# Will this change to a Trainium2 kernel pass its check?

The kernel runs 3 model parts in a row (loftr, wavlm, wan) on the 8 cores of one Trainium2 chip. It is written with Tile and Bass and kept as a source tree under src/, which a build step joins into one file. The check builds it, runs it in the instruction-level simulator with the race detector on, and compares the outputs with a reference. The source before the change passes.

## The change

~~~diff
--- a/src/common/exchange.py
+++ b/src/common/exchange.py
@@ -5,8 +5,8 @@
         incs = [cc.remote_dma_broadcast_einops(dst, src, remote_sem=got, **how) for got, (dst, src) in zip(cc.sems, pairs)]
         for got, inc, (dst, _) in zip(cc.sems, incs, pairs):
             cc.wait_inc(got, inc, acquire=[dst])
-def gather(tc, *pairs, pattern=GATHER):
-    _sends(tc, pairs, repeat=pattern)
+def gather(tc, *pairs, pattern=GATHER, stream=None):
+    _sends(tc, pairs, stream=stream, repeat=pattern)
 def scatter(tc, *pairs, pattern=SCATTER):
     _sends(tc, pairs, rearrange=pattern)
 def quiet_gather(tc, dst, src, pattern, after):
--- a/src/common/norms.py
+++ b/src/common/norms.py
@@ -3,7 +3,7 @@
 ACT = mybir.ActivationFunctionType
 def over_tiles(ap, kt):
     return ap.unsqueeze(1).to_broadcast([ap.shape[0], kt, ap.shape[-1]])
-def center_and_scale(h, *, x, xb, ready, ones, banks, c, sq, rs, out, kt, n, eps):
+def center_and_scale(h, *, x, xb, ready, ones, banks, c, sq, rs, out, kt, n, eps, fill=lambda n: None, gaps=(3, 5)):
     nc, pe, act, dve = h.nc, h.pe, h.act, h.dve
     d = float(kt * 128)
     b0, b1 = (b[:, 0:n] for b in banks)
@@ -11,6 +11,7 @@
         ready(k)
         ins = nc.tensor.matmul(b0, lhsT=ones, rhs=xb[:, k, :], start=k == 0, stop=k == kt - 1)
     summed = pe.up(ins)
+    fill(gaps[0])
     dve.wait(pe, summed)
     centred = dve.up(nc.vector.scalar_tensor_tensor(c, over_tiles(b0, kt), -1.0 / d, x, ALU.mult, ALU.add))
     act.wait(dve, centred)
@@ -19,6 +20,7 @@
     for k in range(kt):
         ins = nc.tensor.matmul(b1, lhsT=ones, rhs=sq[:, k, :], start=k == 0, stop=k == kt - 1)
     act.wait(pe, pe.up(ins))
+    fill(gaps[1])
     scale = rsqrt(h, rs, b1, 1.0 / d, eps)
     dve.wait(act, scale)
     return dve.up(nc.vector.tensor_tensor(out, c, over_tiles(rs, kt), ALU.mult))
--- a/src/common/warm.py
+++ b/src/common/warm.py
@@ -3,4 +3,9 @@
     for _ in range(count):
         ins = h.nc.tensor.matmul(bank[:, :], lhsT=k["ident"][:, :], rhs=rhs, start=True, stop=True)
     return h.pe.up(ins)
+def filler(h, k, bank):
+    def fill(count):
+        if count:
+            warm(h, k, bank, count)
+    return fill
 
--- a/src/loftr/attend.py
+++ b/src/loftr/attend.py
@@ -1,20 +1,21 @@
 from concourse import mybir
-from src.loftr.config import HEADS, KT, N, NA, PAIRS
+from src.loftr.config import KT, N, NA
 ALU, ACT = mybir.AluOpType, mybir.ActivationFunctionType
 BF16 = mybir.dt.bfloat16
-def inside(h, k, t, q):
+def inside(h, k, t):
     nc, pe, dve = h.nc, h.pe, h.dve
-    pe.wait(dve, q)
     mask = k["causal"][:, :].unsqueeze(1).to_broadcast([N, 6, N])
     for part in range(2):
         bank = h.bank[4 + part]
-        for i in range(3):
-            p = part * 3 + i
-            ins = nc.tensor.matmul(
-                bank[0:N, i * 160 : (i + 1) * 160], lhsT=t["l_kT"][:, p, :], rhs=t["l_qbd"][:, p, :, :], start=True, stop=True
-            )
+        for i in range(6):
+            head = part * 6 + i
+            for name, cols in (("l_qa", slice(0, NA)), ("l_qb", slice(NA, N))):
+                ins = nc.tensor.matmul(
+                    bank[0:N, i * N + cols.start : i * N + cols.stop], lhsT=t["l_kT"][:, head // 2, :], rhs=t[name][:, head, cols],
+                    start=True, stop=True,
+                )
         dve.wait(pe, pe.up(ins))
-        out = t["l_sm"][:, part * 6 : part * 6 + 6, :]
+        out = t["l_sm"][:, part * 6 : part * 6 + 6, 0:N]
         have = dve.up(nc.vector.tensor_tensor(out, bank[0:N, 0:480].rearrange("p (a n) -> p a n", n=N), mask, ALU.mult))
     return have
 def before(h, k, t):
@@ -33,17 +34,11 @@
         bank = h.bank[2 + part]
         for i in range(6):
             head = part * 6 + i
-            pair, hh = divmod(head, 2)
             out = bank[:, i * 65 : (i + 1) * 65]
-            nc.tensor.matmul(out[0:N], lhsT=t["l_sm"][:, head, :], rhs=t["l_v1"][:, head, :], start=True, stop=False, skip_group_check=True)
-            nc.tensor.matmul(
-                out[0:NA], lhsT=t["l_qbd"][:, pair, hh, 0:NA], rhs=t["l_pab"][:, pair * 65 : pair * 65 + 65],
-                start=False, stop=False, skip_group_check=True,
-            )
-            ins = nc.tensor.matmul(
-                out[NA:N], lhsT=t["l_qbd"][:, pair, hh, NA:N], rhs=t["l_pab"][:, 390 + pair * 65 : 390 + pair * 65 + 65],
-                start=False, stop=True, skip_group_check=True,
-            )
+            pab = t["l_pab"][:, :].rearrange("p (b k e) -> p b k e", b=2, e=65)
+            nc.tensor.matmul(out, lhsT=t["l_sm"][:, head, :], rhs=t["l_v1"][:, head, :], start=True, stop=False)
+            nc.tensor.matmul(out, lhsT=t["l_qa"][:, head, :], rhs=pab[:, 0, head // 2, :], start=False, stop=False)
+            ins = nc.tensor.matmul(out, lhsT=t["l_qb"][:, head, :], rhs=pab[:, 1, head // 2, :], start=False, stop=True)
         dve.wait(pe, pe.up(ins))
         src = bank[0:N, 0:390].rearrange("p (a e) -> p a e", e=65)
         den = t["l_rs"][0:N, part * 6 : part * 6 + 6]
--- a/src/loftr/close.py
+++ b/src/loftr/close.py
@@ -1,5 +1,6 @@
 from concourse import mybir
 from src.common import matmul, norms
+from src.common.warm import filler
 from src.loftr.config import B_M, EPS, G_M, KT, N
 ALU, ACT = mybir.AluOpType, mybir.ActivationFunctionType
 BF16 = mybir.dt.bfloat16
@@ -12,12 +13,13 @@
     x1 = dve.up(nc.vector.tensor_tensor(t["l_x1"][:, :, :], h.bank[5][:, 0:480].rearrange("p (k n) -> p k n", n=N), t["l_xT"][:, :, :], ALU.add))
     act.wait(dve, x1)
     return x1, act.up(nc.scalar.copy(t["l_x1b"][:, :, :], t["l_x1"][:, :, :]))
-def second_norm(h, k, t, x1b):
+def second_norm(h, k, t, x1b, between):
     norms.center_and_scale(
         h, x=t["l_x1"][:, :, :], xb=t["l_x1b"], ready=lambda i: i or h.pe.wait(h.act, x1b), ones=k["ones"][:, :],
         banks=(h.bank[1], h.bank[2]), c=t["l_c"][:, :, :], sq=t["l_sq"][:, :, :], rs=t["l_rs"][:, :],
-        out=t["l_n"][:, :, :], kt=KT, n=N, eps=EPS,
+        out=t["l_n"][:, :, :], kt=KT, n=N, eps=EPS, fill=filler(h, k, h.bank[3]), gaps=(3, 0),
     )
+    between()
     return norms.gain_and_bias(h, x=t["l_n"], out=t["l_h"], gain=k["vecs"][:, G_M : G_M + KT], bias=k["vecs"][:, B_M : B_M + KT], kt=KT)
 def feed_forward(h, k, t, have):
     nc, pe, act, dve = h.nc, h.pe, h.act, h.dve
--- a/src/loftr/front.py
+++ b/src/loftr/front.py
@@ -55,10 +55,9 @@
     act.wait(dve, low)
     up = act.up(nc.scalar.activation(e[:, :], e[:, :], ACT.Exp))
     dve.wait(act, up)
-    for rows, out in outs:
-        shape = dict(n=N)
-        z = bank[rows, 0:480].rearrange("p (k n) -> p k n", **shape)
-        x = e[rows, :].rearrange("p (k n) -> p k n", **shape)
+    for rows, out, cols in outs:
+        z = bank[rows, 0:480].rearrange("p (k n) -> p k n", n=N)[:, :, cols]
+        x = e[rows, :].rearrange("p (k n) -> p k n", n=N)[:, :, cols]
         ins = nc.vector.scalar_tensor_tensor(out, z, 1.0, x, ALU.add, ALU.max)
     return dve.up(ins)
 def _weights(h, s, name):
@@ -75,7 +74,7 @@
     matmul.bias_cols(nc, h.bank[3][:, 0:480], t["l_bias"][0:6, 1, :], k["pick80"], 6, N)
     keys = pe.up(matmul.weight_cols(nc, h.bank[3], t["l_wk"], hT, range(KT), 6, N, wait=_weights(h, s, "k")))
     vals = pe.up(matmul.token_rows(nc, h.bank[4:6], hT, t["l_wv"], t["l_bv"], k["ones"], KT, N, 384, wait=_weights(h, s, "v")))
-    kT = feature_map(h, h.bank[3], keys, t["l_e1"], [(slice(0, 128), t["l_kT"][:, :, :])])
+    kT = feature_map(h, h.bank[3], keys, t["l_e1"], [(slice(0, 128), t["l_kT"][:, :, :], slice(0, N))])
     act.wait(pe, vals)
     for part in range(2):
         src = h.bank[4 + part][0:N, 0:384].rearrange("p (a b) -> p a b", b=64)
@@ -85,10 +84,12 @@
     nc, pe = h.nc, h.pe
     matmul.bias_cols(nc, h.bank[6][:, 0:480], t["l_bias"][0:6, 0, :], k["pick80"], 6, N)
     qs = pe.up(matmul.weight_cols(nc, h.bank[6], t["l_wq"], t["l_h"], range(KT), 6, N))
-    return feature_map(
-        h, h.bank[6], qs, t["l_e2"],
-        [(slice(0, 64), t["l_qbd"][0:64, :, 0, :]), (slice(64, 128), t["l_qbd"][64:128, :, 1, :])],
-    )
+    outs = []
+    for half in range(2):
+        rows = slice(half * 64, half * 64 + 64)
+        for name, cols in (("l_qa", slice(0, NA)), ("l_qb", slice(NA, N))):
+            outs.append((rows, t[name][rows, half : 12 : 2, cols], cols))
+    return feature_map(h, h.bank[6], qs, t["l_e2"], outs)
 def states(h, k, t, kT, v1):
     nc, pe, act, dve = h.nc, h.pe, h.act, h.dve
     pe.wait(dve, kT)
--- a/src/loftr/layer.py
+++ b/src/loftr/layer.py
@@ -2,12 +2,15 @@
 from src.common.warm import warm
 from src.common.lanes import GELU, LN_EXP
 from src.loftr import attend, close, front
+from src.wan import crosskv
 def _names(t, *names):
     return [t["l_" + n] for n in names]
 def opening(h, s, k, t, ins):
     nc = h.nc
     with h.section("loftr_front", [*s.ring, s.small, s.rows]):
-        nc.gpsimd.memset(t["l_qbd"][:, :, :, :], 0.0)
+        nc.gpsimd.memset(t["l_qa"][:, :, :], 0.0)
+        nc.gpsimd.memset(t["l_qb"][:, :, :], 0.0)
+        nc.gpsimd.memset(t["l_sm"][:, :, 80:128], 0.0)
         zeroed = h.pool.up(nc.gpsimd.memset(t["l_v1"][:, :, :], 1.0))
         front.loads(h, s, k, t, ins)
         h.table(LN_EXP)
@@ -33,30 +36,38 @@
         h.dve.holds(*_names(t, "xT", "c", "sq", "rs", "n", "h", "kT", "e1", "v1", "send"), *used)
         h.dve.holds(*(k[n] for n in ("ident", "ones", "vecs")))
         h.act.holds(*_names(t, "c", "sq", "e1", "v1", "knat", "send", "n", "h"), k["vecs"], *used)
-        h.pool.holds(t["l_qbd"], *(k[n] for n in ("flip", "swap", "causal", "pick80", "pick64", "earlier", "every", "percore", "cols", "table", "eye")))
+        h.pool.holds(*_names(t, "qa", "qb", "sm"), *(k[n] for n in ("flip", "swap", "causal", "pick80", "pick64", "earlier", "every", "percore", "cols", "table", "eye")))
+def queries(h, k, t):
+    with h.section("loftr_queries"):
+        front.queries(h, k, t)
+        warm(h, k, h.bank[3], 4)
+        h.pe.holds(*_names(t, "wq", "h", "bias"), k["ident"], k["pick80"], h.bank[6], h.bank[3])
+        h.act.holds(t["l_e2"])
+        h.dve.holds(*_names(t, "e2", "qa", "qb"), h.bank[6])
 def inside(h, k, t):
     with h.section("loftr_inside"):
-        attend.inside(h, k, t, front.queries(h, k, t))
-        vectors.turn(h, k["vecs"], t["l_vrows"], 12, 24, k["ident"], h.bank[7])
-        warm(h, k, h.bank[3], 4)
-        h.pe.holds(*_names(t, "kT", "qbd", "vrows", "wq", "h", "bias"), k["ident"], k["pick80"], *h.bank[3:8])
-        h.act.holds(t["l_e2"])
-        h.dve.holds(*_names(t, "sm", "e2", "qbd"), k["causal"], k["vecs"], *h.bank[4:8])
+        attend.inside(h, k, t)
+        vectors.turn(h, k["vecs"], t["l_vrows"], 12, 24, k["ident"], h.bank[6])
+        h.pe.holds(*_names(t, "kT", "qa", "qb", "vrows"), k["ident"], *h.bank[4:7])
+        h.dve.holds(t["l_sm"], k["causal"], k["vecs"], *h.bank[4:7])
 def prefix(h, k, t):
     with h.section("loftr_prefix"):
         attend.before(h, k, t)
-        warm(h, k, h.bank[7], 10)
-        h.pe.holds(t["l_got"], k["earlier"], k["every"], k["ident"], *h.bank[0:2], h.bank[7])
+        h.pe.holds(t["l_got"], k["earlier"], k["every"], *h.bank[0:2])
         h.act.holds(t["l_pre"], h.bank[0])
         h.dve.holds(t["l_pre"], h.bank[1])
-def closing(h, k, t):
+def closing(h, k, t, n):
     with h.section("loftr_close"):
+        counts = []
+        banks = [h.bank[3], h.bank[4]]
         mixed = attend.mix(h, k, t)
         x1, x1b = close.project(h, k, t, mixed)
-        have = close.second_norm(h, k, t, x1b)
+        have = close.second_norm(h, k, t, x1b, lambda: counts.extend(crosskv.project(h, k, n, banks)))
         h.table(GELU)
+        crosskv.store(h, n, banks, counts)
+        h.pe.holds(n["n_memT"], n["n_wckv"], n["n_bckv"], at=counts[1])
         y = close.feed_forward(h, k, t, have)
-        h.pe.holds(*_names(t, "sm", "v1", "qbd", "pab", "mix", "mixT", "x1b", "sq", "h", "hid", "wo", "wup", "wdown", "bias"), *h.bank)
+        h.pe.holds(*_names(t, "sm", "v1", "qa", "qb", "pab", "mix", "mixT", "x1b", "sq", "h", "hid", "wo", "wup", "wdown", "bias"), *h.bank)
         h.pe.holds(*(k[n] for n in ("ident", "ones", "pick80")))
         h.dve.holds(*_names(t, "rs", "mix", "x1", "xT", "c", "sq", "n", "h", "y"), k["vecs"], *h.bank)
         h.act.holds(*_names(t, "mixT", "x1", "x1b", "c", "sq", "hid", "n", "h"), k["vecs"], *h.bank)
--- a/src/loftr/plan.py
+++ b/src/loftr/plan.py
@@ -19,14 +19,15 @@
     ("l_kT", [128, 6, 80], BF16, "AC", 9472),
     ("l_e1", [128, 480], F32, "AC", 10432),
     ("l_e2", [128, 480], F32, "AC", 12352),
-    ("l_qbd", [128, 6, 2, 80], BF16, "AC", 14272),
+    ("l_qa", [128, 12, 128], BF16, "WM", 0),
+    ("l_qb", [128, 12, 128], BF16, "WM", 3072),
     ("l_v1", [80, 12, 65], BF16, "AC", 16192),
     ("l_knat", [80, 768], BF16, "AC", 17760),
     ("l_send", [128, 780], BF16, "AC", 19296),
     ("l_got", [128, 780], BF16, "AC", 26496),
     ("l_pre", [128, 780], BF16, "AC", 28064),
     ("l_pab", [128, 780], BF16, "AC", 29632),
-    ("l_sm", [80, 12, 80], BF16, "AC", 33344),
+    ("l_sm", [80, 12, 128], BF16, "WM", 6144),
     ("l_x1", [128, 6, 80], F32, "AC", 36864),
     ("l_mix", [80, 768], BF16, "AC", 10432),
     ("l_mixT", [128, 6, 80], BF16, "AC", 12352),
--- a/src/schedule.py
+++ b/src/schedule.py
@@ -37,23 +37,24 @@
         loftr_front.later_loads(s, l, ins, ("o",))
     wavlm.zeros(h, k, w)
     exchange.scatter(tc, (l["l_got"][:, :], l["l_send"][:, :]), pattern=exchange.ROWS)
-    loftr.inside(h, k, l)
-    wan.mem_columns(h, k, n)
+    loftr.queries(h, k, l)
     with h.section("small_wavlm", [s.late]):
         wavlm_loads.small_loads(h, s.late, nc.scalar, k, w, ins)
     loftr.prefix(h, k, l)
     exchange.scatter(tc, (l["l_pab"][:, :], l["l_pre"][:, :]), pattern=exchange.ROWS)
-    wan.cross_project(h, k, n)
+    loftr.inside(h, k, l)
+    wan.mem_columns(h, k, n)
     with h.section("small_wan", [s.late]):
         wan_loads.vector_rows(h, s.late, nc.scalar, k["rows2"], ins)
     with s.block(h, "stream_wavlm", gate=l["l_pab"]):
         loftr_front.later_loads(s, l, ins, ("mup", "mdown"))
-        wavlm_loads.loads(s, w, ins)
-        wan_loads.slot_columns(h, s, n, ins)
+        wavlm_loads.loads(s, w, ins, ("k", "v", "q"))
+    loftr.closing(h, k, l, n)
+    with s.block(h, "stream_wavlm_o"):
+        wavlm_loads.loads(s, w, ins, ("o",))
     exchange.quiet_gather(
         tc, n["n_kv2g"][:, :, :, :, :].rearrange("p t a r c -> p (t a) r c"), flat(n["n_kvs2"], "p t a c -> p (t a) c"),
         "R p j c -> S p j R c", l["l_pab"][:, :])
-    loftr.closing(h, k, l)
     wavlm.vector_table(h, k, w)
     wan.cond(h, k, n)
     wavlm.project(h, s, k, w, l["l_y"], l["l_y"][:, :, 0:NA])
@@ -69,37 +70,40 @@
         wan_loads.late_small(h, s.late, nc.sync, n, ins)
     exchange.gather(tc, *((flat(w[f"w_xg{c}"]), flat3(w[f"w_nb{c}"])) for c in range(2)))
     wan.modulation(h, k, n)
-    exchange.gather(tc, (n["n_modg"][:, :].rearrange("p (r c) -> p r c", r=8), n["n_msend"][:, :]))
+    exchange.gather(tc, (n["n_modg"][:, :].rearrange("p (r c) -> p r c", r=8), n["n_msend"][:, :]), stream="mod")
     exchange.quiet_gather(tc, y0_all[:, :, :], l["l_ynat"][:, :], "R p f -> S R p f", w["w_xg1"][:, :, :, :])
-    with s.block(h, "stream_cross", gate=w["w_xg1"]):
-        wan_loads.square(s, n, ins, "cq", range(0, 3))
+    with s.block(h, "stream_slots", gate=w["w_xg1"]):
+        wan_loads.slot_columns(h, s, n, ins)
+        wan_loads.square(s, n, ins, "cq", range(0, 1))
     wavlm.feed_forward(h, k, w)
     exchange.scatter(tc, *((flat(w[f"w_parts{c}"]), flat(w[f"w_part{c}"])) for c in range(2)))
     wan.spread(h, k, n)
     wan.fold(h, n, range(0, 6))
     wan.keep_warm(h, k, 8)
     with s.block(h, "stream_o", gate=w["w_parts1"]):
-        wan_loads.square(s, n, ins, "o", range(0, 3))
+        wan_loads.square(s, n, ins, "cq", range(1, 3))
     wavlm.finish(h, k, w)
     wan.input_norm(h, k, n, w)
     exchange.gather(tc, (flat(n["n_ng"]), flat3(n["n_wn"])))
     wan.rope_tables(h, k, n)
     with s.block(h, "stream_cq", gate=n["n_ng"]):
         wan_loads.square(s, n, ins, "cq", range(3, 4))
-        wan_loads.square(s, n, ins, "o", range(3, 4))
-        wan_loads.square(s, n, ins, "co", range(0, 1))
+        wan_loads.square(s, n, ins, "o", range(0, 1))
     wan.keep_warm(h, k, 8)
     wan.queries_keys(h, k, n)
     exchange.gather(tc, (n["n_sg"][:, :], n["n_srow"][:, :]), pattern="R p f -> S (R p) f")
     wan.values_rope(h, k, n)
     wan.keep_warm(h, k, 6, bank=5)
     with s.block(h, "stream_co", gate=n["n_sg"]):
-        wan_loads.square(s, n, ins, "co", range(1, 4))
+        wan_loads.square(s, n, ins, "o", range(1, 4))
+        wan_loads.square(s, n, ins, "co", range(0, 2))
     wan.self_attention(h, k, n)
     exchange.scatter(tc, (flat(n["n_recv"]), flat(n["n_send"])))
     wan.keep_warm(h, k, 10)
     wan.zeros(h, n)
     wavlm.rows_out(h, k, w)
+    with s.block(h, "stream_last", gate=n["n_recv"]):
+        wan_loads.square(s, n, ins, "co", range(2, 4))
     wan.token_stages(h, k, n, w)
     with s.block(h, "stream_ffn"):
         wan_loads.feed_forward(s, n, ins)
--- a/src/wan/crosskv.py
+++ b/src/wan/crosskv.py
@@ -19,16 +19,21 @@
         have = lane.up(copy(t["n_memT"][:, b * 4 : b * 4 + 4, :], view.rearrange("p (k r) -> p k r", r=256)))
         pe.wait(lane, have)
 def project(h, k, t, banks):
-    nc, pe, act, dve = h.nc, h.pe, h.act, h.dve
+    nc, pe = h.nc, h.pe
+    counts = []
     for tt, bank in enumerate(banks):
         out = bank[:, 0:384]
         nc.tensor.matmul(out, lhsT=k["ones"][0:1, :], rhs=t["n_bckv"][0:1, :], start=True, stop=False)
         for kk in range(12):
             ins = nc.tensor.matmul(out, lhsT=t["n_memT"][:, kk, tt * 128 : tt * 128 + 128], rhs=t["n_wckv"][:, kk, :], start=False, stop=kk == 11)
-        done = pe.up(ins)
+        counts.append(pe.up(ins))
+    return counts
+def store(h, t, banks, counts):
+    nc, act, dve = h.nc, h.act, h.dve
+    for tt, bank in enumerate(banks):
         lane, copy = (act, nc.scalar.copy) if tt else (dve, nc.vector.tensor_copy)
-        lane.wait(pe, done)
-        lane.up(copy(t["n_kvs2"][:, tt, :, :], out.rearrange("p (a c) -> p a c", a=2)))
+        lane.wait(h.pe, counts[tt])
+        lane.holds(t["n_kvs2"], at=lane.up(copy(t["n_kvs2"][:, tt, :, :], bank[:, 0:384].rearrange("p (a c) -> p a c", a=2))))
 def keys(h, k, t, banks):
     nc, pe, act, dve = h.nc, h.pe, h.act, h.dve
     vecs = k["vecs2"]
--- a/src/wan/layer.py
+++ b/src/wan/layer.py
@@ -26,12 +26,6 @@
         h.pe.holds(*_names(t, "mem", "memT"), k["ident"], *h.bank[0:3])
         h.act.holds(t["n_memT"], h.bank[1])
         h.dve.holds(t["n_memT"], h.bank[0], h.bank[2])
-def cross_project(h, k, t):
-    with h.section("wan_cross_project"):
-        crosskv.project(h, k, t, h.bank[3:5])
-        h.pe.holds(*_names(t, "memT", "wckv", "bckv"), k["ones"], *h.bank[3:5])
-        h.act.holds(t["n_kvs2"], h.bank[4])
-        h.dve.holds(t["n_kvs2"], h.bank[3])
 def cross_keys(h, k, t):
     with h.section("wan_keys"):
         crosskv.keys(h, k, t, h.bank[0:3])
--- a/src/wan/tokens.py
+++ b/src/wan/tokens.py
@@ -1,6 +1,7 @@
 import math
 from concourse import mybir
 from src.common import attend, matmul, norms
+from src.common.warm import filler
 from src.wan.config import D, EPS, GATE1, KT, N, SCALE, SCALE2, SHIFT2
 ALU, ACT = mybir.AluOpType, mybir.ActivationFunctionType
 def tiles(bank, n=N):
@@ -107,7 +108,7 @@
     norms.center_and_scale(
         h, x=t["n_x3"][:, :, :], xb=t["n_x3b"], ready=lambda i: i % 6 or h.pe.wait(h.act, x3b[i // 6]), ones=k["ones"][:, :],
         banks=(h.bank[6], h.bank[7]), c=t["n_c"][:, :, :], sq=t["n_sq"][:, :, :], rs=t["n_rs"][:, :],
-        out=t["n_n"][:, :, :], kt=KT, n=N, eps=EPS,
+        out=t["n_n"][:, :, :], kt=KT, n=N, eps=EPS, fill=filler(h, k, h.bank[5]), gaps=(5, 8),
     )
     return norms.gain_and_bias(
         h, x=t["n_n"], out=None, gain=t["n_mods"][:, SCALE2 : SCALE2 + 12], bias=t["n_mods"][:, SHIFT2 : SHIFT2 + 12], kt=KT,
--- a/src/wavlm/close.py
+++ b/src/wavlm/close.py
@@ -1,5 +1,6 @@
 from concourse import mybir
 from src.common import ffn, matmul, norms
+from src.common.warm import filler
 from src.wavlm.config import B_A, B_M, EPS, G_A, G_M, KT, N
 ALU = mybir.AluOpType
 BF16 = mybir.dt.bfloat16
@@ -7,7 +8,7 @@
     norms.center_and_scale(
         h, x=t[x][:, :, :], xb=t[xb], ready=lambda i: i or h.pe.wait(h.act, count), ones=k["ones"][:, :],
         banks=(h.bank[6], h.bank[7]), c=t["w_c"][:, :, :], sq=t["w_sq"][:, :, :], rs=t["w_rs"][:, :],
-        out=t["w_c"][:, :, :], kt=KT, n=N, eps=EPS,
+        out=t["w_c"][:, :, :], kt=KT, n=N, eps=EPS, fill=filler(h, k, h.bank[2]),
     )
     return norms.gain_and_bias(h, x=t["w_c"], out=t[out], gain=k["vecs2"][:, gain : gain + KT], bias=k["vecs2"][:, bias : bias + KT], kt=KT)
 def project(h, k, t, x):
--- a/src/wavlm/qkv.py
+++ b/src/wavlm/qkv.py
@@ -3,8 +3,8 @@
 from src.common.stream import weight_view
 from src.wavlm.config import KT, N
 ALU, ACT = mybir.AluOpType, mybir.ActivationFunctionType
-def loads(s, t, ins):
-    for name in ("k", "v", "q", "o"):
+def loads(s, t, ins, names):
+    for name in names:
         s.halves(("w", name), t["w_w" + name], ins["wavlm_w_" + name], parts=1)
 def ffn_loads(s, t, ins):
     for name in ("up", "down"):
~~~

## Review

The diff moves l_sm from region AC to region WM and replaces l_qbd of AC by l_qa and l_qb in WM; l_qa, l_qb and l_sm get offsets 0, 3072 and 6144. Which tiles in src/ are placed in WM, at which offsets and sizes, and could any of them share the bytes 0 to 9216 with the three tiles?

~~~text
$ grep -rnE '"WM"|"WA"|"l_[a-z0-9]+", \[|REGION|region' src
src/wan/plan.py:13:    ("n_wckv", [128, 12, 384], BF16, "WM", 18432),
src/wan/plan.py:20:    ("n_kv2g", [128, 2, 2, 8, 192], BF16, "WM", 0),
src/wan/plan.py:21:    ("n_k2T", [128, 12, 256], BF16, "WM", 12288),
src/wan/plan.py:37:    ("n_cs", [128, 2, 768], BF16, "WM", 24576),
src/wan/plan.py:46:    ("n_pT", [128, 4, 768], BF16, "WM", 18432),
src/wan/plan.py:68:    ("n_hid", [112, 5, 512], BF16, "WM", 18432),
src/wan/plan.py:71:    ("n_yall", [128, 8, 768], BF16, "WM", 0),
src/common/arena.py:4:def region_starts():
src/common/arena.py:10:STARTS, TOTAL = region_starts()
src/common/arena.py:17:    def place(self, name, shape, dtype, region, offset=0):
src/common/arena.py:21:        assert offset % 32 == 0 and offset + size <= SIZES[region], (name, offset, size, region)
src/common/arena.py:22:        t = self.nc.alloc_sbuf_tensor_at(name, list(shape), dtype, offset=self.base + STARTS[region] + offset)
src/common/arena.py:26:        return {name: self.place(name, shape, dtype, region, offset) for name, shape, dtype, region, offset in rows}
src/loftr/plan.py:3:    ("l_wk", [128, 6, 768], BF16, "W1", 0),
src/loftr/plan.py:4:    ("l_wv", [128, 6, 768], BF16, "W1", 9216),
src/loftr/plan.py:5:    ("l_wq", [128, 6, 768], BF16, "W1", 18432),
src/loftr/plan.py:6:    ("l_wo", [128, 6, 768], BF16, "W1", 27648),
src/loftr/plan.py:7:    ("l_wup", [128, 6, 1536], BF16, "W1", 36864),
src/loftr/plan.py:8:    ("l_wdown", [128, 12, 768], BF16, "W1", 55296),
src/loftr/plan.py:9:    ("l_bias", [12, 5, 128], BF16, "CK", 7264),
src/loftr/plan.py:10:    ("l_bv", [1, 768], BF16, "CK", 8544),
src/loftr/plan.py:11:    ("l_vrows", [128, 128], BF16, "CK", 10080),
src/loftr/plan.py:12:    ("l_xrow", [80, 768], BF16, "AC", 1856),
src/loftr/plan.py:14:    ("l_c", [128, 6, 80], F32, "AC", 4352),
src/loftr/plan.py:15:    ("l_sq", [128, 6, 80], BF16, "AC", 6272),
src/loftr/plan.py:16:    ("l_rs", [128, 80], F32, "AC", 7232),
src/loftr/plan.py:17:    ("l_n", [128, 6, 80], BF16, "AC", 7552),
src/loftr/plan.py:18:    ("l_h", [128, 6, 80], BF16, "AC", 8512),
src/loftr/plan.py:20:    ("l_e1", [128, 480], F32, "AC", 10432),
src/loftr/plan.py:21:    ("l_e2", [128, 480], F32, "AC", 12352),
src/loftr/plan.py:22:    ("l_qbd", [128, 6, 2, 80], BF16, "AC", 14272),
src/loftr/plan.py:23:    ("l_v1", [80, 12, 65], BF16, "AC", 16192),
src/loftr/plan.py:24:    ("l_knat", [80, 768], BF16, "AC", 17760),
src/loftr/plan.py:25:    ("l_send", [128, 780], BF16, "AC", 19296),
src/loftr/plan.py:26:    ("l_got", [128, 780], BF16, "AC", 26496),
src/loftr/plan.py:27:    ("l_pre", [128, 780], BF16, "AC", 28064),
src/loftr/plan.py:28:    ("l_pab", [128, 780], BF16, "AC", 29632),
src/loftr/plan.py:29:    ("l_sm", [80, 12, 80], BF16, "AC", 33344),
src/loftr/plan.py:30:    ("l_x1", [128, 6, 80], F32, "AC", 36864),
src/loftr/plan.py:31:    ("l_mix", [80, 768], BF16, "AC", 10432),
(44 lines in all)
~~~

WM also holds n_kv2g at 0, n_k2T at 12288, n_wckv at 18432 and n_yall at 0; l_qa, l_qb and l_sm take 3072 bytes each (12 x 128 x 2), so bytes 0 to 9216 fall inside n_kv2g (12288 bytes). Which further tiles does src/wan/plan.py place beside n_memT and the weights n_wcq and n_wo, whose loads the diff moves?

~~~text
$ cat -n src/wan/plan.py | sed -n '1,80p'
1	from src.common.arena import BF16, F32
2	ROWS = [
3	    ("n_wmod", [128, 12, 1152], BF16, "W1", 36864),
4	    *((f"n_wo{q}", [128, 3, 1536], BF16, "W1", 9216 * q) for q in range(4)),
5	    *((f"n_wcq{q}", [128, 3, 1536], BF16, "W1", 36864 + 9216 * q) for q in range(4)),
6	    *((f"n_wco{q}", [128, 3, 1536], BF16, "W2", 9216 * q) for q in range(4)),
7	    ("n_wup", [128, 12, 560], BF16, "W1", 0),
8	    ("n_wdown", [112, 5, 1536], BF16, "W1", 13440),
9	    *((f"n_hg{c}", [128, 8, 3, 64], BF16, "W1", 36864 + 3072 * c) for c in range(4)),
10	    *((f"n_part{c}", [128, 8, 3, 64], BF16, "W1", 49152 + 3072 * c) for c in range(4)),
11	    *((f"n_parts{c}", [128, 8, 3, 64], BF16, "W1", 61440 + 3072 * c) for c in range(4)),
12	    ("n_raw", [128, 12, 3, 256], BF16, "W1", 0),
13	    ("n_wckv", [128, 12, 384], BF16, "WM", 18432),
14	    ("n_wf", [128, 6, 6, 128], BF16, "WF", 0),
15	    ("n_mem", [128, 2, 1536], BF16, "W2", 36864),
16	    ("n_memT", [128, 12, 256], BF16, "W2", 27648),
17	    ("n_junk", [128, 1536], BF16, "W1", 66048),
18	    ("n_junk32", [128, 2, 3, 128], F32, "W2", 30720),
19	    ("n_kvs2", [128, 2, 2, 192], BF16, "AC", 31232),
20	    ("n_kv2g", [128, 2, 2, 8, 192], BF16, "WM", 0),
21	    ("n_k2T", [128, 12, 256], BF16, "WM", 12288),
22	    ("n_modg", [128, 72], F32, "CK", 15456),
23	    ("n_mods", [128, 72], F32, "CK", 15744),
24	    ("n_sc", [128, 12], BF16, "CK", 16032),
25	    ("n_mod0", [128, 12], BF16, "CK", 16064),
26	    ("n_bslot", [128, 8], F32, "CK", 16096),
27	    ("n_btmp", [128, 6], F32, "CK", 16320),
28	    ("n_msend", [128, 9], F32, "CK", 16160),
29	    ("n_gg", [128, 12], F32, "CK", 16224),
30	    ("n_r2", [128, 2], F32, "CK", 16288),
31	    ("n_bias", [12, 4, 128], BF16, "CK", 7264),
32	    ("n_bckv", [1, 384], BF16, "CK", 5152),
33	    ("n_wn", [128, 6, 64], BF16, "AC", 29888),
34	    ("n_ng", [128, 8, 6, 64], BF16, "W2", 18432),
35	    ("n_csn", [128, 12, 64], BF16, "W1", 64512),
36	    ("n_dup", [128, 12, 128], BF16, "W2", 24576),
37	    ("n_cs", [128, 2, 768], BF16, "WM", 24576),
38	    ("n_kq", [128, 1792], BF16, "AC", 0),
39	    ("n_rot", [128, 1792], BF16, "AC", 3584),
40	    ("n_sqr", [128, 2, 512], BF16, "AC", 7168),
41	    ("n_t1", [128, 2, 512], BF16, "AC", 9216),
42	    ("n_t2", [128, 2, 512], BF16, "AC", 33472),
43	    ("n_rk", [128, 512], F32, "AC", 11264),
44	    ("n_p", [128, 3, 512], BF16, "AC", 13312),
45	    ("n_v", [128, 4, 256], BF16, "AC", 16384),
46	    ("n_pT", [128, 4, 768], BF16, "WM", 18432),
47	    ("n_srow", [1, 1024], BF16, "AC", 25280),
48	    ("n_sg", [8, 1024], BF16, "AC", 31424),
49	    ("n_neg", [128, 6], F32, "AC", 23296),
50	    ("n_tot", [128, 6], F32, "AC", 23328),
51	    ("n_rq", [128, 6], F32, "AC", 23360),
52	    ("n_send", [128, 8, 2, 64], BF16, "AC", 18432),
53	    ("n_recv", [128, 8, 2, 64], BF16, "AC", 20480),
54	    ("n_mixB", [128, 4, 64], BF16, "AC", 22784),
55	    ("n_x2", [128, 12, 64], F32, "W2", 36864),
56	    ("n_x2b", [128, 12, 64], BF16, "W2", 39936),
57	    ("n_x3", [128, 12, 64], F32, "W2", 41472),
58	    ("n_x3b", [128, 12, 64], BF16, "W2", 44544),
59	    ("n_q2p", [128, 6, 4, 64], BF16, "AC", 0),
60	    ("n_p2", [128, 6, 256], BF16, "AC", 3072),
61	    ("n_pT2", [128, 12, 128], BF16, "AC", 6144),
62	    ("n_cmix", [128, 12, 64], BF16, "AC", 9216),
63	    ("n_c", [128, 12, 64], F32, "AC", 10752),
64	    ("n_sq", [128, 12, 64], BF16, "AC", 13824),
65	    ("n_n", [128, 12, 64], BF16, "AC", 15360),
66	    *((f"n_h3{c}", [128, 3, 64], BF16, "AC", 16896 + 384 * c) for c in range(4)),
67	    ("n_rs", [128, 64], F32, "AC", 22528),
68	    ("n_hid", [112, 5, 512], BF16, "WM", 18432),
69	    ("n_y", [128, 12, 64], BF16, "AC", 0),
70	    ("n_ynat", [128, 768], BF16, "AC", 3072),
71	    ("n_yall", [128, 8, 768], BF16, "WM", 0),
72	]
~~~

n_kv2g covers WM 0 to 12288, so remote writes from quiet_gather land on l_qa, l_qb and l_sm, which attend.mix reads inside loftr_close; n_memT lies at W2 27648 to 33792 and n_mem at W2 36864. From the exchange hunk of the diff: how does quiet_gather order its remote writes against readers on the receiving core, and what do the arguments after and stream do?

~~~text
$ cat -n src/common/exchange.py | sed -n '1,40p'
1	ALL = [list(range(8))]
2	GATHER, SCATTER, ROWS = "R p f -> S p R f", "R p S f -> S p R f", "R (S p) f -> S (R p) f"
3	def _sends(tc, pairs, stream=None, **how):
4	    with tc.collective(replica_groups=ALL, shared_outs=[dst for dst, _ in pairs], sems=len(pairs), stream=stream) as cc:
5	        incs = [cc.remote_dma_broadcast_einops(dst, src, remote_sem=got, **how) for got, (dst, src) in zip(cc.sems, pairs)]
6	        for got, inc, (dst, _) in zip(cc.sems, incs, pairs):
7	            cc.wait_inc(got, inc, acquire=[dst])
8	def gather(tc, *pairs, pattern=GATHER):
9	    _sends(tc, pairs, repeat=pattern)
10	def scatter(tc, *pairs, pattern=SCATTER):
11	    _sends(tc, pairs, rearrange=pattern)
12	def quiet_gather(tc, dst, src, pattern, after):
13	    pool = tc.nc.gpsimd
14	    gate = pool.keepalive_nop([pool.lower_ap(after)])
15	    with tc.issue_after(gate.ins):
16	        _sends(tc, [(dst, src)], stream="quiet", repeat=pattern)
~~~

quiet_gather passes after to a pool nop, then runs tc.collective with stream quiet under issue_after on that nop; the lines do not show how receivers are protected. Where in lib/ are entry barrier, stream sharing and semaphores of a collective defined?

~~~text
$ grep -rnE 'shared_outs|def collective|stream=|issue_after|stream:' lib/concourse
(library or docs, not printed)
~~~

The hits for stream and shared_outs did not show the collective of TileContext. Open hazards so far: remote writes to n_kv2g over l_qa, l_qb and l_sm; n_memT against weights in W2; banks 3 and 4 of crosskv.store. Where do docs/ say how a collective orders shared outputs across cores and streams?

~~~text
$ grep -rnE 'shared_outs|issue_after|stream="|streams? (is|are|of|runs|share)|same stream' docs
(library or docs, not printed)
~~~

The protection of receivers is not settled. The diff moves wavlm_loads of o behind loftr.closing and lengthens the life of n_memT at W2 27648: which offsets does the plan of wavlm give to w_wk, w_wv, w_wq and w_wo, and does one cover n_memT?

~~~text
$ cat -n src/wavlm/plan.py | sed -n '1,60p'
1	from src.common.arena import BF16, F32
2	ROWS = [
3	    ("w_wk", [128, 6, 768], BF16, "W2", 0),
4	    ("w_wv", [128, 6, 768], BF16, "W2", 9216),
5	    ("w_wq", [128, 6, 768], BF16, "W2", 18432),
6	    ("w_wo", [128, 6, 768], BF16, "W2", 27648),
7	    ("w_wup", [128, 6, 384], BF16, "W2", 36864),
8	    ("w_wdown", [128, 3, 768], BF16, "W2", 41472),
9	    ("w_bias", [6, 5, 128], BF16, "CK", 10336),
10	    ("w_bv", [1, 768], BF16, "CK", 11616),
11	    ("w_mixT", [128, 6, 64], BF16, "CK", 13152),
12	    ("w_vs", [64, 768], BF16, "CK", 13920),
13	    ("w_pos", [128, 6, 256], BF16, "WF", 0),
14	    ("w_qbd", [128, 6, 2, 64], BF16, "WF", 3072),
15	    ("w_vn", [128, 2, 768], BF16, "WF", 4608),
16	    ("w_vg", [64, 8, 768], BF16, "AC", 0),
17	    ("w_kg", [128, 8, 6, 64], BF16, "AC", 12288),
18	    ("w_ks", [128, 6, 64], BF16, "AC", 18432),
19	    ("w_neg", [128, 6], F32, "AC", 19200),
20	    ("w_sum", [128, 6], F32, "AC", 19232),
21	    ("w_x1", [128, 6, 64], F32, "AC", 19456),
22	    ("w_x1b", [128, 6, 64], BF16, "AC", 20992),
23	    ("w_rs", [128, 64], F32, "AC", 21760),
24	    ("w_sq", [128, 6, 64], BF16, "AC", 22016),
25	    ("w_p", [128, 6, 256], BF16, "AC", 25280),
26	    ("w_pT", [128, 12, 128], BF16, "AC", 28352),
27	    ("w_c", [128, 6, 64], F32, "AC", 31424),
28	    ("w_n", [128, 6, 64], F32, "AC", 32960),
29	    *((f"w_nb{c}", [128, 3, 64], BF16, "AC", 34496 + 384 * c) for c in range(2)),
30	    ("w_hid", [128, 3, 512], BF16, "AC", 35264),
31	    *((f"w_xg{c}", [128, 8, 3, 64], BF16, "W2", 3072 * c) for c in range(2)),
32	    *((f"w_part{c}", [128, 8, 3, 64], BF16, "W2", 6144 + 3072 * c) for c in range(2)),
33	    *((f"w_parts{c}", [128, 8, 3, 64], BF16, "W2", 12288 + 3072 * c) for c in range(2)),
34	    ("w_x2", [128, 6, 64], F32, "AC", 25280),
35	    ("w_x2b", [128, 6, 64], BF16, "AC", 26816),
36	    ("w_y", [128, 6, 64], BF16, "AC", 27584),
37	    ("w_ynat", [64, 768], BF16, "AC", 28352),
38	]
~~~

src/wavlm/plan.py puts w_wo on W2 27648, over n_memT (27648 to 33792), while w_wk, w_wv and w_wq end at 27648. The diff also drops HEADS and PAIRS, adds holds with at, and uses NA in front.py: where are section, holds and the loaders defined or still used?

~~~text
$ grep -rnE 'def (holds|section|block|up|wait|halves|square|warm|slot_columns|later_loads|keep_warm|feature_map|load)\b|HEADS|PAIRS|import .*\bNA\b|^NA|, NA|n_raw|at=' src
src/wan/tokens.py:20:def halves(wait, counts):
src/wan/tokens.py:33:    pe.holds(*(t[f"n_wo{q}"] for q in range(4)), t["n_recv"], at=done[1])
src/wan/tokens.py:46:    pe.holds(*(t[f"n_wcq{q}"] for q in range(4)), at=done[1])
src/wan/config.py:1:D, HEADS, HD, FF, T, MEM = 1536, 12, 128, 4480, 512, 256
src/wan/layer.py:19:def keep_warm(h, k, count, bank=7):
src/wan/layer.py:74:                h, k, t, at=qkv.AT[slot], n=qkv.WIDTH[slot], bank=h.bank[i], buffer=i % 2, free=done[i - 2] if i > 1 else 0,
src/wan/plan.py:12:    ("n_raw", [128, 12, 3, 256], BF16, "W1", 0),
src/wan/mod.py:36:                bank[:, i : i + 1], lhsT=t["n_raw"][:, kk, i // 2, (i % 2) * 128 : (i % 2) * 128 + 128],
src/wan/mod.py:59:            low = t["n_raw"][:, 6 + kk, :, bass.ds(at[0], 128)]
src/wan/mod.py:60:            top = t["n_raw"][:, kk, :, bass.ds(at[1], 128)]
src/wan/loads.py:8:    def up(dst, src):
src/wan/loads.py:33:def slot_columns(h, s, t, ins):
src/wan/loads.py:37:        s.load(t["n_raw"][:, :, i, :], weight_view(ins["wan_" + name])[:, :, bass.ds(first * 128, 256)], t["n_raw"])
src/wan/loads.py:38:def square(s, t, ins, name, parts):
src/wan/qkv.py:47:    act.holds(t["n_srow"], at=act.n)
src/wan/qkv.py:50:    dve.holds(t["n_srow"], at=dve.n)
src/wavlm/config.py:1:D, HEADS, HD, FF = 768, 12, 64, 3072
src/wavlm/close.py:28:        act.holds(t[f"w_nb{c}"], at=act.up(nc.scalar.copy(t[f"w_nb{c}"][:, :, :], t["w_n"][:, 3 * c : 3 * c + 3, :])))
src/wavlm/qkv.py:13:    def up(dst, src):
src/wavlm/qkv.py:36:    act.holds(t["w_ks"], at=act.up(nc.scalar.copy(t["w_ks"][:, :, :], view)))
src/wavlm/qkv.py:41:    dve.holds(t["w_vs"], at=dve.up(ins))
src/schedule.py:8:from src.loftr.config import NA, NB
src/schedule.py:113:    nc.scalar.dma_start(out=y0[512:640, :].rearrange("(r p) f -> r p f", p=NB), in_=y0_all[:, NA:, :])
src/common/warm.py:1:def warm(h, k, bank, count):
src/common/stream.py:11:    def block(self, h, name, gate=None, small=None):
src/common/stream.py:18:    def load(self, dst, src, holds, engine=None):
src/common/stream.py:25:        lane.holds(holds, at=lane.n)
src/common/stream.py:27:    def halves(self, key, dst, w, parts=2):
src/common/lanes.py:6:    def up(self, ins, by=1):
src/common/lanes.py:13:    def wait(self, lane, count):
src/common/lanes.py:16:    def holds(self, *tensors, at=None):
src/common/lanes.py:37:    def section(self, name, extra=()):
src/common/ffn.py:4:def up(h, *, x, w, bias, hid, tiles, rows, banks):
src/common/ffn.py:40:            act.holds(dst, at=act.n)
src/common/ffn.py:41:            dve.holds(dst, at=dve.n)
src/common/matmul.py:38:def square(h, *, banks, w, x, bias, pick, ready, n=64):
src/common/exchange.py:9:    _sends(tc, pairs, repeat=pattern)
src/common/exchange.py:16:        _sends(tc, [(dst, src)], stream="quiet", repeat=pattern)
src/common/norms.py:43:            dve.holds(chunks[k // 3], at=dve.n)
src/common/norms.py:44:            act.holds(chunks[k // 3], at=act.n)
(53 lines in all)
~~~

The last lines show n_raw filled by slot_columns (src/wan/loads.py 33 to 37) at W1 0 and read in src/wan/mod.py at lines 36, 59 and 60; holds and section sit in src/common/lanes.py. The diff moves slot_columns behind wan.cond and wan.modulation: which functions contain those three reads, and what do their waits need?

~~~text
$ cat -n src/wan/mod.py | sed -n '1,75p'
1	from concourse import bass, mybir
2	from src.common.consts import HALF
3	from src.wan.config import B_MOD, B_SLOT, COND, SCALE1, SCALE2, SHIFT1
4	ALU, ACT = mybir.AluOpType, mybir.ActivationFunctionType
5	def silu(h, k, t):
6	    nc, act, dve = h.nc, h.act, h.dve
7	    cond = k["vecs2"][:, COND : COND + 12]
8	    half = act.up(nc.scalar.activation(t["n_mods"][:, 0:12], cond, ACT.Tanh, scale=0.5))
9	    dve.wait(act, half)
10	    dve.then(nc.vector.tensor_scalar(t["n_mods"][:, 12:24], t["n_mods"][:, 0:12], 0.5, 0.5, ALU.mult, ALU.add))
11	    return dve.up(nc.vector.tensor_tensor(t["n_sc"][:, :], t["n_mods"][:, 12:24], cond, ALU.mult))
12	def columns(h, k, t, bank):
13	    nc, pe, dve = h.nc, h.pe, h.dve
14	    for n in range(9):
15	        for kk in range(12):
16	            ins = nc.tensor.matmul(
17	                bank[:, n : n + 1], lhsT=t["n_wmod"][:, kk, n * 128 : n * 128 + 128], rhs=t["n_sc"][:, kk : kk + 1],
18	                start=kk == 0, stop=kk == 11,
19	            )
20	    dve.wait(pe, pe.up(ins))
21	    dve.up(nc.vector.tensor_tensor(t["n_msend"][:, :], bank[:, 0:9], k["vecs2"][:, B_MOD : B_MOD + 9], ALU.add))
22	def spread(h, t):
23	    nc, dve = h.nc, h.dve
24	    g, m = t["n_modg"], t["n_mods"]
25	    nc.vector.tensor_copy(m[:, :], g[:, :])
26	    dve.then(nc.vector.tensor_copy(t["n_mod0"][:, :], g[:, SHIFT1 : SHIFT1 + 12]))
27	    for at in (SCALE1, SCALE2):
28	        ins = nc.vector.tensor_scalar(m[:, at : at + 12], g[:, at : at + 12], 1.0, None, ALU.add)
29	    return dve.up(ins)
30	def slot_bias(h, k, t, bank, ready):
31	    nc, pe, dve = h.nc, h.pe, h.dve
32	    pe.wait(dve, ready)
33	    for i in range(6):
34	        for kk in range(12):
35	            ins = nc.tensor.matmul(
36	                bank[:, i : i + 1], lhsT=t["n_raw"][:, kk, i // 2, (i % 2) * 128 : (i % 2) * 128 + 128],
37	                rhs=t["n_mod0"][:, kk : kk + 1], start=kk == 0, stop=kk == 11,
38	            )
39	    dve.wait(pe, pe.up(ins))
40	    pair = bank[:, 0:6].rearrange("p (a e) -> p a e", e=2)
41	    out = t["n_bslot"][:, 0:6].rearrange("p (a e) -> p a e", e=2)
42	    tmp = t["n_btmp"][:, 0:6].rearrange("p (a e) -> p a e", e=2)
43	    mask = [k["percore"][:, HALF + i : HALF + i + 1] for i in range(2)]
44	    for slot in range(2):
45	        ins = nc.vector.tensor_scalar(tmp[:, :, slot], pair[:, :, 0], mask[slot], None, ALU.mult)
46	    dve.then(ins)
47	    for slot in range(2):
48	        ins = nc.vector.scalar_tensor_tensor(out[:, :, slot], pair[:, :, 1], mask[1 - slot], tmp[:, :, slot], ALU.mult, ALU.add)
49	    dve.then(ins)
50	    return dve.up(nc.vector.tensor_tensor(t["n_bslot"][:, 0:6], t["n_bslot"][:, 0:6], k["vecs2"][:, B_SLOT : B_SLOT + 6], ALU.add))
51	def fold(h, t, rows):
52	    nc, act, dve = h.nc, h.act, h.dve
53	    wf = t["n_wf"][:, :, :, :].rearrange("p k (a e) c -> p k a e c", e=2)
54	    halves = [h.me(e) % 2 for e in (nc.scalar, nc.vector)]
55	    done = []
56	    for kk in rows:
57	        for slot in range(2):
58	            at = [x * 128 if slot == 0 else (1 - x) * 128 for x in halves]
59	            low = t["n_raw"][:, 6 + kk, :, bass.ds(at[0], 128)]
60	            top = t["n_raw"][:, kk, :, bass.ds(at[1], 128)]
61	            tmp = t["n_junk32"][:, slot, :, :]
62	            if len(done) > 1:
63	                act.wait(dve, done[-2])
64	            have = act.up(nc.scalar.activation(tmp, low, ACT.Copy, scale=t["n_mods"][:, SCALE1 + 6 + kk : SCALE1 + 7 + kk]))
65	            dve.wait(act, have)
66	            done.append(dve.up(nc.vector.scalar_tensor_tensor(
67	                wf[:, kk, :, slot, :], top, t["n_mods"][:, SCALE1 + kk : SCALE1 + kk + 1], tmp, ALU.mult, ALU.add)))
~~~

n_raw is read in slot_bias and fold; slot_bias also reads n_mod0, which spread writes, so in the shown order both likely stand behind stream_slots. The diff splits queries off and takes pe.wait(dve, q) away, and puts at=counts[1] into holds: what do holds and section in src/common/lanes.py build?

~~~text
$ cat -n src/common/lanes.py | sed -n '1,80p'
1	from contextlib import contextmanager
2	LN_EXP, GELU = "natural_log_exp_and_others", "gelu_apprx_tanh_and_others"
3	class Lane:
4	    def __init__(self, tc, engine, name):
5	        self.e, self.sem, self.n, self.held = engine, tc.alloc_semaphore(name), 0, []
6	    def up(self, ins, by=1):
7	        ins.then_inc(self.sem, by)
8	        self.n += by
9	        return self.n
10	    def then(self, ins):
11	        self.wait(self, self.up(ins))
12	        return self.n
13	    def wait(self, lane, count):
14	        if count:
15	            self.e.wait_ge(lane.sem, count)
16	    def holds(self, *tensors, at=None):
17	        self.held.append((at, [t[:] for t in tensors]))
18	class Hands:
19	    def __init__(self, tc):
20	        self.tc, self.nc = tc, tc.nc
21	        nc = tc.nc
22	        self.pe, self.act, self.dve, self.pool = (
23	            Lane(tc, e, n) for e, n in ((nc.tensor, "pe"), (nc.scalar, "act"), (nc.vector, "dve"), (nc.gpsimd, "pool"))
24	        )
25	        self.sp = Lane(tc, nc.sync, "sp")
26	        self.lanes = [self.pe, self.act, self.dve, self.pool, self.sp]
27	        self._me = {}
28	        self.bank = [nc.alloc_psum_tensor(f"bank{i}", [128, 512]) for i in range(8)]
29	    def me(self, engine):
30	        key = str(engine.engine)
31	        if key not in self._me:
32	            self._me[key] = engine.partition_id()
33	        return self._me[key]
34	    def table(self, name):
35	        self.nc.scalar.preload_act_table_set(name)
36	    @contextmanager
37	    def section(self, name, extra=()):
38	        done = {}
39	        lanes = [*self.lanes, *extra]
40	        for lane in lanes:
41	            lane.n, lane.held = 0, []
42	        with self.tc.tile_critical(name=name, done=done):
43	            yield
44	            for lane in lanes:
45	                assert lane.n or not lane.held, f"{name}: {lane.sem} holds tensors but never counts"
46	                if lane.n:
47	                    done[(lane.sem, lane.n)] = []
48	                for at, tensors in lane.held:
49	                    done.setdefault((lane.sem, at or lane.n), []).extend(tensors)
~~~

lanes.py lines 37 to 49: each section resets the counts and gives tile_critical the tensors that each lane holds, at the count given as at or else at the lane's last count. In closing, crosskv.store copies banks 3 and 4 while PE may go on to feed_forward; in src/loftr/close.py, which banks does feed_forward write?

~~~text
$ cat -n src/loftr/close.py | sed -n '1,60p'
1	from concourse import mybir
2	from src.common import matmul, norms
3	from src.loftr.config import B_M, EPS, G_M, KT, N
4	ALU, ACT = mybir.AluOpType, mybir.ActivationFunctionType
5	BF16 = mybir.dt.bfloat16
6	def project(h, k, t, mixed):
7	    nc, pe, act, dve = h.nc, h.pe, h.act, h.dve
8	    matmul.bias_cols(nc, h.bank[5][:, 0:480], t["l_bias"][0:6, 2, :], k["pick80"], 6, N)
9	    pe.wait(act, mixed)
10	    done = pe.up(matmul.weight_cols(nc, h.bank[5], t["l_wo"], t["l_mixT"], range(KT), 6, N))
11	    dve.wait(pe, done)
12	    x1 = dve.up(nc.vector.tensor_tensor(t["l_x1"][:, :, :], h.bank[5][:, 0:480].rearrange("p (k n) -> p k n", n=N), t["l_xT"][:, :, :], ALU.add))
13	    act.wait(dve, x1)
14	    return x1, act.up(nc.scalar.copy(t["l_x1b"][:, :, :], t["l_x1"][:, :, :]))
15	def second_norm(h, k, t, x1b):
16	    norms.center_and_scale(
17	        h, x=t["l_x1"][:, :, :], xb=t["l_x1b"], ready=lambda i: i or h.pe.wait(h.act, x1b), ones=k["ones"][:, :],
18	        banks=(h.bank[1], h.bank[2]), c=t["l_c"][:, :, :], sq=t["l_sq"][:, :, :], rs=t["l_rs"][:, :],
19	        out=t["l_n"][:, :, :], kt=KT, n=N, eps=EPS,
20	    )
21	    return norms.gain_and_bias(h, x=t["l_n"], out=t["l_h"], gain=k["vecs"][:, G_M : G_M + KT], bias=k["vecs"][:, B_M : B_M + KT], kt=KT)
22	def feed_forward(h, k, t, have):
23	    nc, pe, act, dve = h.nc, h.pe, h.act, h.dve
24	    for lane, count in have:
25	        pe.wait(lane, count)
26	    hid = []
27	    for part in range(2):
28	        bank = h.bank[6 + part]
29	        matmul.bias_cols(nc, bank[:, 0:480], t["l_bias"][0:12, 4, :], k["pick80"], 6, N, first=part * 6)
30	        done = pe.up(matmul.weight_cols(nc, bank, t["l_wup"], t["l_h"], range(KT), 6, N, first=part * 6))
31	        act.wait(pe, done)
32	        hid.append(act.up(nc.scalar.activation(
33	            t["l_hid"][:, part * 6 : part * 6 + 6, :], bank[:, 0:480].rearrange("p (k n) -> p k n", n=N), ACT.Gelu_apprx_tanh)))
34	    matmul.bias_cols(nc, h.bank[0][:, 0:480], t["l_bias"][0:6, 3, :], k["pick80"], 6, N)
35	    for part in range(2):
36	        pe.wait(act, hid[part])
37	        ins = matmul.weight_cols(nc, h.bank[0], t["l_wdown"], t["l_hid"], range(6 * part, 6 * part + 6), 6, N, last=part == 1)
38	    done = pe.up(ins)
39	    dve.wait(pe, done)
40	    return dve.up(nc.vector.tensor_tensor(
41	        t["l_y"][:, :, :], h.bank[0][:, 0:480].rearrange("p (k n) -> p k n", n=N), t["l_x1"][:, :, :], ALU.add))
42	def token_major(h, k, t):
43	    nc, pe, act = h.nc, h.pe, h.act
44	    view = h.bank[1][0:N, 0:384].bitcast(BF16)
45	    for i in range(KT):
46	        ins = nc.tensor.transpose(view[:, i * 128 : (i + 1) * 128], t["l_y"][:, i, :], k["ident"][:, :])
47	    act.wait(pe, pe.up(ins))
48	    return act.up(nc.scalar.copy(t["l_ynat"][:, :], view))
~~~

feed_forward writes banks 6, 7 and 0 and token_major bank 1, so neither touches banks 3 and 4 while store copies them. n_bckv (CK 5152 to 5920) was read before small_wan loads k["rows2"] and is now read after it, in closing. Which CK bytes do the constants take, and what does warm read?

~~~text
$ grep -rnE '"CK"|rows2|rhs =|gate|\bring\b|key\]|turn' src/common
src/common/warm.py:2:    rhs = k["ident"][:, :].unsqueeze(1).to_broadcast([128, 4, 128])
src/common/warm.py:5:    return h.pe.up(ins)
src/common/arena.py:9:    return out, at
src/common/arena.py:24:        return t
src/common/arena.py:26:        return {name: self.place(name, shape, dtype, region, offset) for name, shape, dtype, region, offset in rows}
src/common/stream.py:7:        self.ring = [Lane(tc, tc.nc.sync, f"ring{i}") for i in range(RING)]
src/common/stream.py:8:        self.turn = 0
src/common/stream.py:11:    def block(self, h, name, gate=None, small=None):
src/common/stream.py:12:        with h.section(name, [*self.ring, *([small] if small else [])]):
src/common/stream.py:13:            if gate is not None:
src/common/stream.py:15:                h.sp.up(sp.keepalive_nop([sp.lower_ap(gate[:])]))
src/common/stream.py:16:                h.sp.holds(gate)
src/common/stream.py:19:        lane = self.ring[self.turn % RING]
src/common/stream.py:20:        self.turn += 1
src/common/stream.py:26:        return lane, lane.n
src/common/stream.py:34:    return w.rearrange("(k p) n -> p k n", p=128)
src/common/lanes.py:9:        return self.n
src/common/lanes.py:12:        return self.n
src/common/lanes.py:32:            self._me[key] = engine.partition_id()
src/common/lanes.py:33:        return self._me[key]
src/common/consts.py:9:    ("ident", [128, 128], BF16, "CK", 0),
src/common/consts.py:10:    ("flip", [128, 128], BF16, "CK", 256),
src/common/consts.py:11:    ("swap", [128, 128], BF16, "CK", 512),
src/common/consts.py:12:    ("ones", [128, 128], BF16, "CK", 768),
src/common/consts.py:13:    ("causal", [80, 80], BF16, "CK", 1024),
src/common/consts.py:14:    ("pick80", [12, 12, 80], BF16, "CK", 1184),
src/common/consts.py:15:    ("pick64", [12, 12, 64], BF16, "CK", 3104),
src/common/consts.py:16:    ("earlier", [128, 128], BF16, "CK", 4640),
src/common/consts.py:17:    ("every", [128, 128], BF16, "CK", 4896),
src/common/consts.py:18:    ("percore", [128, PER_CORE], F32, "CK", 6688),
src/common/consts.py:19:    ("cols", [128, 4], BF16, "CK", 16128),
src/common/consts.py:20:    ("vecs", [128, 24], F32, "CK", 6752),
src/common/consts.py:21:    ("vecs2", [128, 104], F32, "CK", 6848),
src/common/consts.py:22:    ("rows2", [128, 128], BF16, "WF", 7680),
src/common/consts.py:43:    return t
src/common/consts.py:48:    return t
src/common/consts.py:51:    return h.dve.up(h.nc.vector.memset(k["ones"][:, :], 1.0))
src/common/consts.py:55:        return h.pool.up(e.tensor_copy(k[name][:, :, :], eye[0:12, 0:12].unsqueeze(2).to_broadcast([12, 12, n])))
src/common/consts.py:58:    return first
src/common/vectors.py:7:def turn(h, cols, rows, first, count, identity, bank):
(65 lines in all)
~~~

n_bckv at CK 5152 has no other constant on it: every ends at 5152, percore starts at 6688, and rows2 lies in WF. warm reads ident and writes the whole bank, so the fillers in the diff put bank 2 in wavlm and bank 5 in the token stage at risk. Which lines of src/ use or hold those banks, and does a section list them?

~~~text
$ grep -rnE 'h\.bank(\[[25]\]|\[[^]]*[:+][^]]*\]|[^[])|section\("wavlm|section\("wan_tok|section\("wan_(cross|ff|stage)' src
src/wan/tokens.py:31:        h, banks=h.bank[2:4], w=quarters(t, "o"), x=mix, bias=t["n_bias"][:, 0, :], pick=k["pick64"],
src/wan/tokens.py:34:    x2 = gated(h, t, banks=h.bank[2:4], done=done, gate=GATE1, base=lambda b: y, out="n_x2")
src/wan/tokens.py:42:    banks = h.bank[5:7]
src/wan/tokens.py:75:        h, k, score=score, banks=h.bank[0:3], p=t["n_p2"], pT=t["n_pT2"], neg=t["n_neg"], total=t["n_tot"], turn_banks=h.bank[3:5]
src/wan/tokens.py:96:        h, banks=h.bank[2:4], w=quarters(t, "co"), x=t["n_cmix"], bias=t["n_bias"][:, 2, :], pick=k["pick64"],
src/wan/tokens.py:102:        x3 = dve.up(nc.vector.tensor_tensor(t["n_x3"][:, cols, :], tiles(h.bank[2 + b]), t["n_x2"][:, cols, :], ALU.add))
src/wan/layer.py:25:        crosskv.turn_mem(h, k, t, h.bank[0:3])
src/wan/layer.py:26:        h.pe.holds(*_names(t, "mem", "memT"), k["ident"], *h.bank[0:3])
src/wan/layer.py:28:        h.dve.holds(t["n_memT"], h.bank[0], h.bank[2])
src/wan/layer.py:30:    with h.section("wan_cross_project"):
src/wan/layer.py:31:        crosskv.project(h, k, t, h.bank[3:5])
src/wan/layer.py:32:        h.pe.holds(*_names(t, "memT", "wckv", "bckv"), k["ones"], *h.bank[3:5])
src/wan/layer.py:37:        crosskv.keys(h, k, t, h.bank[0:3])
src/wan/layer.py:38:        h.pe.holds(t["n_kv2g"], k["ident"], *h.bank[0:3])
src/wan/layer.py:39:        h.act.holds(*_names(t, "kv2g", "junk", "r2", "gg", "k2T"), *h.bank[0:3])
src/wan/layer.py:40:        h.dve.holds(*_names(t, "kv2g", "gg", "r2", "k2T"), k["vecs2"], *h.bank[0:3])
src/wan/layer.py:43:        mod.slot_bias(h, k, t, h.bank[5], mod.spread(h, t))
src/wan/layer.py:44:        h.pe.holds(*_names(t, "raw", "mod0"), h.bank[5])
src/wan/layer.py:45:        h.dve.holds(*_names(t, "mod0", "modg", "mods", "bslot", "btmp"), k["vecs2"], k["percore"], h.bank[5])
src/wan/layer.py:53:        rope.tables(h, k, t, h.bank[4:6])
src/wan/layer.py:54:        h.pe.holds(t["n_dup"], k["ident"], *h.bank[4:6])
src/wan/layer.py:55:        h.act.holds(t["n_cs"], h.bank[5])
src/wan/layer.py:60:        h.pe.holds(w["w_y"], w["w_sq"], k["ones"], *h.bank[6:8])
src/wan/layer.py:62:        h.dve.holds(w["w_y"], w["w_c"], w["w_rs"], t["n_wn"], *h.bank[6:8])
src/wan/layer.py:66:        h.pe.holds(*_names(t, "ng", "wf", "sqr"), k["cols"], *h.bank[0:6])
src/wan/layer.py:67:        h.act.holds(*_names(t, "sqr", "bslot"), *h.bank[0:6])
src/wan/layer.py:68:        h.dve.holds(*_names(t, "kq", "bslot"), k["vecs2"], *h.bank[0:6])
src/wan/layer.py:77:        h.pe.holds(*_names(t, "ng", "wf", "kq"), k["swap"], *h.bank[0:4], *h.bank[6:8])
src/wan/layer.py:78:        h.act.holds(t["n_v"], *h.bank[6:8])
src/wan/layer.py:80:        h.dve.holds(*_names(t, "v", "cs", "t1", "t2", "rot"), *h.bank[0:4], *h.bank[6:8])
src/wan/layer.py:85:        h.pe.holds(*_names(t, "sg", "rot", "p", "v", "pT"), k["ones"], k["ident"], *h.bank)
src/wan/layer.py:86:        h.act.holds(*_names(t, "rk", "rq", "p", "neg", "tot", "pT", "send", "bslot"), *h.bank)
src/wan/layer.py:87:        h.dve.holds(*_names(t, "rk", "rq", "rot", "p", "neg", "tot", "pT", "send", "bslot"), k["percore"], *h.bank)
src/wan/layer.py:93:    with h.section("wan_tokens"):
src/wan/layer.py:101:        h.pe.holds(k["pick64"], k["ones"], k["ident"], *h.bank)
src/wan/layer.py:102:        h.act.holds(*_names(t, "x2", "x2b", "sq", "rs", "p2", "neg", "tot", "pT2", "cmix", "x3", "x3b", "c", "n", "mods"), *h.bank)
src/wan/layer.py:103:        h.dve.holds(*_names(t, "mixB", "x2", "mods", "q2p", "rs", "neg", "tot", "p2", "pT2", "cmix", "x3", "c", "n"), w["w_y"], *h.bank)
src/wan/layer.py:105:    with h.section("wan_ffn"):
src/wan/layer.py:108:        have = ffn.up(h, x=x, w=t["n_wup"], bias=bias, hid=t["n_hid"], tiles=UP_TILES, rows=UP_ROWS, banks=h.bank)
src/wan/layer.py:110:        ffn.down(h, hid=t["n_hid"], w=t["n_wdown"], part=part, tiles=UP_TILES, rows=UP_ROWS, banks=h.bank, have=have, reuse=UP_TILES)
(94 lines in all)
~~~

wan_tokens holds every bank and ident on PE (layer.py 101), so the bank 5 filler there is listed; the printed part did not show whether the wavlm sections hold bank 2, which stays open. The stream mod semantics also stay open.

## Verdict

1. The change moves cross K/V projection into loftr_close, pads query tiles in WM, delays weight loads and adds warm fillers.
2. n_memT (W2 27648 to 33792) now lives into closing under w_wo (W2 27648). The load of w_wo moves behind closing; w_wk, w_wv and w_wq end at 27648. PE holds n_memT at counts[1], after its last matmul. Closed, given that Tile honours holds (lanes.py 42 to 49).
3. l_qa, l_qb and l_sm use WM 0 to 9216, under n_kv2g. Its gather now follows closing and lists n_kv2g in shared_outs (exchange.py 4); closing holds the three tiles on PE. Likely closed; the overlap tracking itself was not read.
4. store copies banks 3 and 4 while PE continues; feed_forward writes 6, 7 and 0, token_major 1 (close.py 28 to 44). Closed.
5. n_raw arrives later, but its readers are slot_bias and fold (mod.py 36, 59, 60), and slot_bias runs after mod.spread in the same section (layer.py 43), behind stream_slots. n_wo0 still loads after fold. Closed.
6. n_bckv (CK 5152) meets no constant; rows2 is in WF. Closed.
7. The removed pe.wait on q is replaced by the holds of queries on l_qa and l_qb. Likely closed.
8. Open: bank 2 in the wavlm sections, unread code in loftr/attend.py, and stream mod. The weightiest risk, w_wo over n_memT, comes out ordered; a pass is likely.

Forecast: passes.

## The check

~~~text
tile_stack_loftr_wavlm_wan.py: 37 modules, 1890 lines
Relative error of output 0 in the simulator: 3.018e-03
Relative error of output 1 in the simulator: 8.437e-03
Relative error of output 2 in the simulator: 8.072e-03
1 passed
~~~

## What the pass rests on

The check passed with three outputs below 1 percent error, so the order of w_wo against n_memT held. The place to test is the separate block stream_wavlm_o behind loftr.closing. Which lines of src/schedule.py load k, v, q and o?

~~~text
$ cat -n src/schedule.py | sed -n '28,72p'
28	    ins["table"] = nc.inline_tensor(consts.table_data(), name="table_in")[:, :]
29	    ins["percore"] = nc.inline_tensor(consts.per_core_data().reshape(8 * 128, consts.PER_CORE), name="percore_in")[:, :]
30	    y0_all = nc.dram_tensor("y0_all", [8, 80, 768], BF16)
31	    y1_all = nc.dram_tensor("y1_all", [8, 64, 768], BF16)
32	    loftr.opening(h, s, k, l, ins)
33	    with s.block(h, "stream_loftr", small=s.late):
34	        wan_loads.mem_rows(s, n, ins)
35	        wan_loads.cross_columns(s, n, ins)
36	        wan_loads.bias_rows(s.late, nc.sync, n, ins)
37	        loftr_front.later_loads(s, l, ins, ("o",))
38	    wavlm.zeros(h, k, w)
39	    exchange.scatter(tc, (l["l_got"][:, :], l["l_send"][:, :]), pattern=exchange.ROWS)
40	    loftr.queries(h, k, l)
41	    with h.section("small_wavlm", [s.late]):
42	        wavlm_loads.small_loads(h, s.late, nc.scalar, k, w, ins)
43	    loftr.prefix(h, k, l)
44	    exchange.scatter(tc, (l["l_pab"][:, :], l["l_pre"][:, :]), pattern=exchange.ROWS)
45	    loftr.inside(h, k, l)
46	    wan.mem_columns(h, k, n)
47	    with h.section("small_wan", [s.late]):
48	        wan_loads.vector_rows(h, s.late, nc.scalar, k["rows2"], ins)
49	    with s.block(h, "stream_wavlm", gate=l["l_pab"]):
50	        loftr_front.later_loads(s, l, ins, ("mup", "mdown"))
51	        wavlm_loads.loads(s, w, ins, ("k", "v", "q"))
52	    loftr.closing(h, k, l, n)
53	    with s.block(h, "stream_wavlm_o"):
54	        wavlm_loads.loads(s, w, ins, ("o",))
55	    exchange.quiet_gather(
56	        tc, n["n_kv2g"][:, :, :, :, :].rearrange("p t a r c -> p (t a) r c"), flat(n["n_kvs2"], "p t a c -> p (t a) c"),
57	        "R p j c -> S p j R c", l["l_pab"][:, :])
58	    wavlm.vector_table(h, k, w)
59	    wan.cond(h, k, n)
60	    wavlm.project(h, s, k, w, l["l_y"], l["l_y"][:, :, 0:NA])
61	    exchange.gather(tc, (flat(w["w_kg"]), flat3(w["w_ks"])), (w["w_vg"][:, :, :], w["w_vs"][:, :]))
62	    loftr.rows_out(h, k, l)
63	    wan.cross_keys(h, k, n)
64	    wan.keep_warm(h, k, 8)
65	    wavlm.attention(h, s, k, w, l["l_y"], l["l_y"][:, :, 0:NA])
66	    with s.block(h, "stream_mod", gate=w["w_vg"], small=s.late):
67	        wan_loads.mod_columns(s, n, ins, 0)
68	        wan_loads.mod_columns(s, n, ins, 1)
69	        wavlm_loads.ffn_loads(s, w, ins)
70	        wan_loads.late_small(h, s.late, nc.sync, n, ins)
71	    exchange.gather(tc, *((flat(w[f"w_xg{c}"]), flat3(w[f"w_nb{c}"])) for c in range(2)))
72	    wan.modulation(h, k, n)
~~~

The lines show k, v and q loaded in stream_wavlm at line 51, before closing at line 52, and o alone in stream_wavlm_o at lines 53 and 54. This patch moves only the load of o back in front of closing. Does the check then report n_memT overwritten by w_wo?

Loading w_wo behind loftr.closing keeps the DMA off W2 27648 to 36864 until crosskv.project has read n_memT at 27648 to 33792. With o loaded in stream_wavlm at line 51, the load stands after mem_columns and before closing in program order, so Tile likely orders it after the writes of n_memT and lets closing wait behind it. PE then reads n_memT bytes that w_wo last wrote: the check on reads should stop the run at that matmul with a conflict between n_memT and w_wo.

~~~diff
--- a/src/schedule.py
+++ b/src/schedule.py
@@ -48,10 +48,8 @@
         wan_loads.vector_rows(h, s.late, nc.scalar, k["rows2"], ins)
     with s.block(h, "stream_wavlm", gate=l["l_pab"]):
         loftr_front.later_loads(s, l, ins, ("mup", "mdown"))
-        wavlm_loads.loads(s, w, ins, ("k", "v", "q"))
+        wavlm_loads.loads(s, w, ins, ("k", "v", "q", "o"))
     loftr.closing(h, k, l, n)
-    with s.block(h, "stream_wavlm_o"):
-        wavlm_loads.loads(s, w, ins, ("o",))
     exchange.quiet_gather(
         tc, n["n_kv2g"][:, :, :, :, :].rearrange("p t a r c -> p (t a) r c"), flat(n["n_kvs2"], "p t a c -> p (t a) c"),
         "R p j c -> S p j R c", l["l_pab"][:, :])
~~~

Likely a bad read: the build should succeed and the simulator should stop at the crosskv.project matmul in src/wan/crosskv.py, saying that the read of n_memT is potentially conflicting with w_wo; no race detector name should appear.

~~~text
tile_stack_loftr_wavlm_wan.py: 37 modules, 1888 lines
E   concourse.bass_interp.WorkerFailure: Worker process crashed during simulation: 1 (exit code 1), 2 (exit code 1), 3 (exit code 1), 4 (exit code 1), 5 (exit code 1), 6 (exit code 1), 7 (exit code 1), 8 (exit code 1)
E   Worker 1 raised RuntimeError: Attempt to read data for sbuf tensor timed_kernel/n_memT_215 (id: 128) accessed memory that's potentially conflicting with
E     - timed_kernel/w_wo_148 (debug: Some(OpDebugInfo(OpDebugInfoData { op_name: None, tensorizer_id: None, filename: Some("tile_stack_loftr_wavlm_wan.py"), lineno: Some(25), bass_funcname: Some("common_arena__Arena.place"), kernel_name: Some("test_tile_stack_loftr_wavlm_wan:timed_kernel"), 
E    [len(self.mem_ids) = 186]
E   caused by RuntimeError: in instruction I-841: OpDebugInfo(OpDebugInfoData { op_name: None, tensorizer_id: None, filename: Some("tile_stack_loftr_wavlm_wan.py"), lineno: Some(597), bass_funcname: Some("wan_crosskv__project"), kernel_name: Some("test_tile_stack_loftr_wavlm_wan:timed_kernel"), 
E   (The other workers' errors are in this exception's `raised`, and on stderr.)
1 failed
~~~

## Why

In src/wavlm/plan.py w_wo starts at W2 27648, and in src/wan/plan.py n_memT starts there too. The change moves the matmuls of crosskv.project, which read n_memT, into loftr.closing, and moves the load of w_wo into stream_wavlm_o, behind closing in src/schedule.py. That version passed. With that load put back into stream_wavlm, between wan.mem_columns and closing, worker 1 stopped in wan_crosskv__project: its read of n_memT potentially conflicted with w_wo. The runs do not isolate the other edits, such as the fillers or l_qa, l_qb and l_sm under n_kv2g.

In these runs the kernel passed with the load of w_wo behind crosskv.project in program order, as it also stands in the source before the change, and failed with it between wan.mem_columns and crosskv.project.

Read before the verdict: src/wan/plan.py:1-80, src/common/exchange.py:1-40, src/wavlm/plan.py:1-60, src/wan/mod.py:1-75, src/common/lanes.py:1-80, src/loftr/close.py:1-60.
